# Will this change to a Trainium2 kernel pass its check?

The kernel runs 3 model parts in a row (eva02, sana, gemma270) on the 8 cores of one Trainium2 chip. It is written with Tile and Bass and kept as a source tree under src/, which a build step joins into one file. The check builds it, runs it in the instruction-level simulator with the race detector on, and compares the outputs with a reference. The source before the change passes.

## The change

~~~diff
--- a/src/eva02/layer.py
+++ b/src/eva02/layer.py
@@ -72,7 +72,7 @@
     rope.combine(m, L, "k", 1, 4, act)
     norm_in.turn_weight_parts(m, L, "v", 7, act)
     m.preload("Exp")
-def rest(m, L, cols, rows, with_half, beside_norm):
+def rest(m, L, cols, rows, with_half, beside_norm, at_end):
     clear_old(m, L)
     marks = project.project(m, L)
     project.moments(m, L, marks)
@@ -84,14 +84,16 @@
     L.zh_at, L.zhT_at = {}, {}
     hidden.normalize(m, L, 1)
     ffn.begin_down(m, rows, 2)
-    beside_norm()
+    back = beside_norm()
     warm.keep(m, 6, 3, L.half_at[1])
     hidden.turned(m, L, 1, cols, (4, 5, 6), (m.act, m.dve, m.act))
+    back()
     hidden.normalize(m, L, 0)
     own_turned = lambda half: half == 0 and hidden.turned(m, L, 0, cols, (7, 4, 5), (m.act, m.dve, m.act))
     marks = ffn.down(m, L, 1, 0, own_turned)
     part_at = pair.send_sums(m, "part", L.part_peer, L.part, C.SPANS, marks, 0)
     m.stream.hold("s_q0", part_at)
     marks = ffn.down(m, L, 0, 2)
+    at_end()
     L.y_at = pair.finish(m, L.x1, L.part_peer, part_at, L.y, C.SPANS, marks, 2, with_half)
 
--- a/src/eva02/project.py
+++ b/src/eva02/project.py
@@ -10,7 +10,6 @@
         a, b = half * 512, half * 512 + 512
         dense.begin(m, half, 512, rows.row("eva02_b_o", a, b), (0, m.const["eye"], L.own[:, a:b]))
     beside()
-    warm.keep(m, 6, 6)
 def project(m, L):
     marks = []
     views = [m.stream.use(f"e_o{i}") for i in range(3)]
--- a/src/gemma270/cache.py
+++ b/src/gemma270/cache.py
@@ -1,11 +1,13 @@
 from src.common import turn
 from src.gemma270 import config as C
 GROUPS = [(b, t, min(t + 4, C.TILES)) for b in range(C.SEQS) for t in range(0, C.TILES, 4)]
-def turn_keys(m, L, group, bank, lane):
+def turn_keys(m, L, group, bank):
     b, t0, t1 = GROUPS[group]
     sources = [L.k[:, b, t, f, :] for t in range(t0, t1) for f in range(2)]
     done = turn.blocks(m, bank, sources, [L.kv_at["k", b]])
     src = m.psum.half_words(bank, len(sources) * 128)
     dst = L.k[:, b, t0:t1, :, :].rearrange("p t f e -> p (t f e)")
-    L.keys_at = getattr(L, "keys_at", []) + [turn.out_plain(m, lane, dst, src, bank, done)]
+    def back(lane):
+        L.keys_at = getattr(L, "keys_at", []) + [turn.out_plain(m, lane, dst, src, bank, done)]
+    return back
 
--- a/src/sana/layer.py
+++ b/src/sana/layer.py
@@ -1,26 +1,31 @@
 from src.common import pair, warm
 from src.sana import config as C, ffn, mix, norm_in, project, qkv
-def to_norm(m, L, cols, rows, beside_norm, beside_state):
+def to_shares(m, L, cols, rows, beside_norm):
     L.m1.close(C.EPS)
-    qkv.begin(m, rows)
+    qkv.begin(m, rows, ("k", 2), ("v", 0))
     beside_norm()
-    warm.keep(m, 7, 2, L.m1.joined)
+    warm.keep(m, 3, 4)
     norm_in.turned(m, L, cols)
     m.dve.mark(m.nc.vector.memset(L.part, 0.0))
     qkv.keys(m, L, rows)
     qkv.values(m, L, rows)
     qkv.state(m, L)
-    got = mix.trade(m, L)
-    mix.total(m, L, got)
+    L.shares_at = mix.trade(m, L)
+def from_shares(m, L, cols, rows, beside_state, beside_norm):
+    mix.total(m, L, L.shares_at)
     qkv.queries(m, L, cols)
     beside_state()
-    warm.keep(m, 7, 6)
     project.begin(m, L, rows, 0, 1)
     mix.shares(m, L, lambda: project.begin(m, L, rows, 2))
     ffn.clear_old(m, L)
     project.project(m, L)
-def from_norm(m, L, cols, rows):
+    back = beside_norm()
+    warm.keep(m, 1, 3)
+    project.close(m, L)
+    warm.keep(m, 1, 2, L.m2.joined)
     project.turned(m, L, cols)
+    back()
+    m.stream.hold("s_down1", L.peer_at)
     ffn.up(m, L, cols)
     part_at = pair.send_sums(m, "s_part", L.part_peer, L.sent, C.SPANS, ffn.down(m, L, rows, 1, 4), 4)
     L.y_at = pair.finish(m, L.x1, L.part_peer, part_at, L.y, C.SPANS, ffn.down(m, L, rows, 0, 0), 0)
--- a/src/sana/project.py
+++ b/src/sana/project.py
@@ -1,5 +1,5 @@
 from concourse import mybir
-from src.common import dense, turn, warm
+from src.common import dense, turn
 from src.common.norm import Moments
 from src.sana import config as C
 OP = mybir.AluOpType
@@ -20,9 +20,8 @@
         m.act.wait(L.m2.piece(c, m.psum.bank(bank, C.CHUNK), done))
         L.x1_at.append(m.act.mark(m.nc.scalar.copy(L.x1[:, a:b], m.psum.bank(bank, C.CHUNK))))
         m.bank_free(L.x1_at[-1], bank)
-    warm.keep(m, 1, 4)
+def close(m, L):
     L.m2.close(C.EPS)
-    warm.keep(m, 1, 2, L.m2.joined)
 def turned(m, L, cols):
     m.act.wait(cols.ready)
     m.dve.wait(cols.ready, *L.x1_at)
--- a/src/sana/qkv.py
+++ b/src/sana/qkv.py
@@ -7,8 +7,8 @@
 OPEN = [("k", 0), ("k", 1), ("k", 2), ("v", 0)]
 def term(rows, n, c):
     return rows.row(f"sana_b_{n}", c * C.CHUNK, (c + 1) * C.CHUNK)
-def begin(m, rows):
-    for n, c in OPEN:
+def begin(m, rows, *which):
+    for n, c in which:
         dense.begin(m, BANKS[n] + c, C.CHUNK, term(rows, n, c))
 def chunk(m, L, rows, n, c):
     w = m.stream.use(f"s_{n}{c}")
--- a/src/schedule.py
+++ b/src/schedule.py
@@ -1,5 +1,5 @@
 from concourse import mybir
-from src.common import consts, order
+from src.common import consts, order, warm
 from src.common.arena import Shelf
 from src.common.exchange import Exchange
 from src.common.machine import Machine
@@ -8,7 +8,7 @@
 from src.eva02.plan import Plan as EvaPlan, loads as eva_loads
 from src.gemma270 import cache, layer as gemma, tables as gemma_tables
 from src.gemma270.plan import Plan as GemmaPlan, cols as gemma_cols, load_cache, loads as gemma_loads
-from src.sana import layer as sana, norm_in
+from src.sana import layer as sana, norm_in, qkv as sana_qkv
 from src.sana.plan import Plan as SanaPlan, loads as sana_loads
 EVA_COLS = [("eva02_g_m", 8), ("eva02_b_m", 8), ("eva02_g_hid", 11), ("eva02_b_hid", 11), ("eva02_b_q", 1), ("eva02_b_k", 1), ("eva02_b_v", 1)]
 SANA_COLS = [("sana_g_a", 9), ("sana_b_a", 9), ("sana_g_m", 9), ("sana_b_m", 9), ("sana_b_q", 9), ("sana_b_mup", 12)]
@@ -59,35 +59,40 @@
         load_cache(m, G, "k", E.early_free)
         load_cache(m, G, "v", [], [0])
         m.sp.wait(hello)
-        turn_keys = lambda groups, banks, lane=m.act: [cache.turn_keys(m, G, n, bank, lane) for n, bank in zip(groups, banks)]
-        project.trade(m, E, rows, lambda: turn_keys((0, 1, 2, 3), (2, 3, 4, 5), m.dve))
+        def turn_keys(groups, banks, *lanes):
+            back = [cache.turn_keys(m, G, n, bank) for n, bank in zip(groups, banks)]
+            return lambda: [write(lane) for write, lane in zip(back, lanes)]
+        project.trade(m, E, rows, lambda: turn_keys((0, 1), (2, 3), m.dve, m.act)())
+        scols.turn(4)
+        gcols.turn(5)
         m.sp.wait(E.recv_at)
         m.stream.issue(upto="e_down3")
-        scols.turn(3)
-        gcols.turn(4)
-        eva02.rest(m, E, cols, rows, lambda half, mark: norm_in.moments(m, S, half, mark), lambda: turn_keys([4], [7]))
+        with_half = lambda half, mark: norm_in.moments(m, S, half, mark)
+        at_end = lambda: (sana_qkv.begin(m, rows, ("k", 0), ("k", 1)), warm.keep(m, 6, 3))
+        eva02.rest(m, E, cols, rows, with_half, lambda: turn_keys([2], [7], m.act), at_end)
         load_cache(m, G, "v", [E.own_free], [1])
         m.stream.issue(upto="s_up0")
-    with m.section("sana"):
+    with m.section("sana_shares"):
         m.preload("Gelu_apprx_tanh")
         there = []
         def beside_norm():
             there.append(m.exchange.to_first("y0", y0_all, E.y, E.y_at))
-            turn_keys((5, 6), (6, 7))
-        def beside_state():
-            turn_keys((7, 8, 9), (4, 5, 3), m.dve)
-            gemma_tables.build(m, G, gcols)
-        sana.to_norm(m, S, scols, rows, beside_norm, beside_state)
-        m.stream.issue()
+            turn_keys((3, 4), (6, 7), m.act, m.act)()
+        sana.to_shares(m, S, scols, rows, beside_norm)
+        m.stream.issue(upto="s_up0")
     with tc.manual_schedule(engines={mybir.EngineType.SP}):
-        last_sections(m, E, S, G, scols, rows, outs, there, y0_all, y1_all)
-def last_sections(m, E, S, G, scols, rows, outs, there, y0_all, y1_all):
+        last_sections(m, E, S, G, scols, gcols, rows, turn_keys, outs, there, y0_all, y1_all)
+def last_sections(m, E, S, G, scols, gcols, rows, turn_keys, outs, there, y0_all, y1_all):
     nc, wait = m.nc, m.exchange
     with m.section("y0_there"):
         wait.await_at_first(there[0], y0_all)
+        wait.pass_after(wait.sent["shares"], y0_all)
     store(nc, m.pid, outs[0], y0_all, E.y)
-    with m.section("sana_ffn"):
-        sana.from_norm(m, S, scols, rows)
+    with m.section("sana_state"):
+        beside_state = lambda: gemma_tables.build(m, G, gcols)
+        sana.from_shares(m, S, scols, rows, beside_state, lambda: turn_keys([5], [7], m.act))
+        m.stream.issue()
+        turn_keys((6, 7, 8, 9), (3, 7, 4, 5), m.act, m.dve, m.act, m.dve)()
     with m.section("gemma270_scores"):
         m.preload("Exp")
         there.append(wait.to_first("y1", y1_all, S.y, S.y_at))
~~~

## Review

Starting point: the diff splits the sana section in src/schedule.py, moves the key turns between banks 2 to 7, and divides the stream issue at s_up0. How does src/schedule.py order the sections, the stream issues, the loads and the SP engine before the change?

~~~text
$ cat -n src/schedule.py | sed -n '15,94p'
15	ROWS = [("eva02_b_gate", 0, 0), ("sana_b_o", 0, 1344), ("eva02_b_up", 32, 0), ("sana_b_mdown", 32, 1344)]
16	ROWS += [("sana_b_k", 64, 0), ("sana_b_v", 64, 1152), ("eva02_b_o", 96, 0), ("eva02_b_down", 96, 1024)]
17	def store(nc, pid, out, sent, own, a=0, b=128):
18	    if a == 0:
19	        nc.sync.dma_start(out=order.blocks(out[:, :])[0], in_=own)
20	    target = out[:, :].rearrange("(p s) d -> p s d", s=8)
21	    source = sent.rearrange("(s p) d -> p s d", s=8)
22	    nc.sync.dma_start(out=target[a:b, 1:8], in_=source[a:b, 1:8], cond=pid == 0)
23	def program(tc, ins, outs):
24	    nc = tc.nc
25	    y0_all = nc.dram_tensor("y0_all", [1024, 1024], outs[0].dtype)[:, :]
26	    y1_all = nc.dram_tensor("y1_all", [1024, 1152], outs[0].dtype)[:, :]
27	    m = Machine(tc, ins)
28	    m.stream, m.exchange = Stream(m), Exchange(m)
29	    m.stream.plan(eva_loads(ins) + sana_loads(ins) + gemma_loads(ins))
30	    E = EvaPlan(m)
31	    S = SanaPlan(m, E.y)
32	    G = GemmaPlan(m, S.y)
33	    shelf = Shelf(m.sbuf, "c", "const")
34	    consts.place(m, shelf)
35	    cols = consts.Columns(m, shelf, "e", EVA_COLS)
36	    scols = consts.Columns(m, shelf, "s", SANA_COLS)
37	    gcols = consts.Columns(m, shelf, "g", gemma_cols())
38	    rows = consts.Rows(m, shelf, 2496)
39	    strided = consts.Strided(m, shelf, "eva02_g_a", "eva02_b_a")
40	    with m.section("eva02"):
41	        consts.load(m, m.act)
42	        tokens.load_all(m, E, lambda: strided.load(m.sp))
43	        consts.build(m)
44	        for x in (cols, scols, gcols):
45	            x.clear()
46	        cols.load(m.sp)
47	        eva02.begin(m, E)
48	        eva02.fill(m, E)
49	        rows.clear()
50	        eva02.projections(m, E, cols, strided)
51	        hello = m.exchange.hello(E.arm_at["k", 1])
52	        attend.run(m, E)
53	        m.preload("Silu")
54	        small = [lambda: rows.load(m.sp, ROWS), lambda: scols.load(m.sp), lambda: gcols.load(m.sp), lambda: tokens.load_own(m, E)]
55	        for load, upto in zip(small, ("e_gate0", "e_up0", "e_gate1", "e_up1")):
56	            m.stream.issue(upto=upto)
57	            load()
58	        m.stream.issue(upto="e_up2")
59	        load_cache(m, G, "k", E.early_free)
60	        load_cache(m, G, "v", [], [0])
61	        m.sp.wait(hello)
62	        turn_keys = lambda groups, banks, lane=m.act: [cache.turn_keys(m, G, n, bank, lane) for n, bank in zip(groups, banks)]
63	        project.trade(m, E, rows, lambda: turn_keys((0, 1, 2, 3), (2, 3, 4, 5), m.dve))
64	        m.sp.wait(E.recv_at)
65	        m.stream.issue(upto="e_down3")
66	        scols.turn(3)
67	        gcols.turn(4)
68	        eva02.rest(m, E, cols, rows, lambda half, mark: norm_in.moments(m, S, half, mark), lambda: turn_keys([4], [7]))
69	        load_cache(m, G, "v", [E.own_free], [1])
70	        m.stream.issue(upto="s_up0")
71	    with m.section("sana"):
72	        m.preload("Gelu_apprx_tanh")
73	        there = []
74	        def beside_norm():
75	            there.append(m.exchange.to_first("y0", y0_all, E.y, E.y_at))
76	            turn_keys((5, 6), (6, 7))
77	        def beside_state():
78	            turn_keys((7, 8, 9), (4, 5, 3), m.dve)
79	            gemma_tables.build(m, G, gcols)
80	        sana.to_norm(m, S, scols, rows, beside_norm, beside_state)
81	        m.stream.issue()
82	    with tc.manual_schedule(engines={mybir.EngineType.SP}):
83	        last_sections(m, E, S, G, scols, rows, outs, there, y0_all, y1_all)
84	def last_sections(m, E, S, G, scols, rows, outs, there, y0_all, y1_all):
85	    nc, wait = m.nc, m.exchange
86	    with m.section("y0_there"):
87	        wait.await_at_first(there[0], y0_all)
88	    store(nc, m.pid, outs[0], y0_all, E.y)
89	    with m.section("sana_ffn"):
90	        sana.from_norm(m, S, scols, rows)
91	    with m.section("gemma270_scores"):
92	        m.preload("Exp")
93	        there.append(wait.to_first("y1", y1_all, S.y, S.y_at))
94	        gemma.to_scores(m, G, S.y_at)
~~~

The lines show eva02 issuing the stream up to s_up0, then sana issuing the rest at line 81 before SP turns manual at line 82; the change puts the last m.stream.issue() inside the manual block. From m.stream.hold and m.stream.issue in the diff: how does src/common/stream.py place slots, order issues and apply holds?

~~~text
$ cat -n src/common/stream.py | sed -n '1,80p'
1	from src.common import arena
2	from src.common.arena import BF16
3	def ktiles(w, a, b, rows=None):
4	    lo, hi = rows or (0, w.shape[0])
5	    return w[lo:hi, a:b].rearrange("(k p) n -> p k n", p=128)
6	class Load:
7	    def __init__(self, name, parts):
8	        self.name, self.parts = name, parts
9	        self.ready = self.freed = self.slot = None
10	        self.after = ()
11	class Stream:
12	    def __init__(self, m):
13	        self.m = m
14	        ring = m.sbuf.place("ring", [128, arena.SLOTS, arena.SLOT_BYTES // 2], BF16, "ring", 0)
15	        self.slots = [ring[:, i, :] for i in range(arena.SLOTS)]
16	        self.sems = [m.tc.alloc_semaphore(f"slot{i}") for i in range(arena.SLOTS)]
17	        self.level = [0] * arena.SLOTS
18	        self.loads, self.issued, self.by_name = [], 0, {}
19	    def plan(self, loads):
20	        for load in loads:
21	            i = len(self.loads)
22	            load.slot = i % arena.SLOTS
23	            self.level[load.slot] += 16 * len(load.parts)
24	            load.ready = (self.sems[load.slot], self.level[load.slot], None)
25	            self.loads.append(load)
26	            self.by_name[load.name] = load
27	    def view(self, load, part):
28	        at, shape, _ = load.parts[part]
29	        n = 1
30	        for d in shape[1:]:
31	            n *= d
32	        flat = self.slots[load.slot][0 : shape[0], at : at + n]
33	        return flat if len(shape) == 2 else flat.rearrange("p (a b) -> p a b", b=shape[2])
34	    def use(self, name, part=0):
35	        load = self.by_name[name]
36	        self.m.pe.wait(load.ready)
37	        return self.view(load, part)
38	    def use_all(self, name, n):
39	        load = self.by_name[name]
40	        self.m.pe.wait(load.ready)
41	        tiles = sum(shape[1] for _, shape, _ in load.parts)
42	        return self.slots[load.slot][:, 0 : tiles * n].rearrange("p (k n) -> p k n", n=n)
43	    def done(self, name, mark):
44	        self.by_name[name].freed = mark
45	    def hold(self, name, *marks):
46	        self.by_name[name].after = marks
47	    def issue(self, upto=None):
48	        lane = self.m.sp
49	        while self.issued < len(self.loads):
50	            i = self.issued
51	            load = self.loads[i]
52	            if i >= arena.SLOTS:
53	                lane.wait(self.loads[i - arena.SLOTS].freed)
54	            lane.wait(*load.after)
55	            for part, (_, _, source) in enumerate(load.parts):
56	                lane.e.dma_start(out=self.view(load, part), in_=source).then_inc(self.sems[load.slot], 16)
57	            self.issued += 1
58	            if load.name == upto:
59	                return
~~~

Still from m.stream and m.section in the diff hunks of src/schedule.py: how does src/common/machine.py define section, bank_free, mark, wait and preload?

~~~text
$ cat -n src/common/machine.py | sed -n '1,80p'
1	from contextlib import contextmanager
2	from concourse import mybir
3	from src.common import arena
4	class Lane:
5	    def __init__(self, tc, engine, name):
6	        self.e = engine
7	        self.sem = tc.alloc_semaphore(f"{name}_count")
8	        self.n, self.seen, self.section = 0, {}, None
9	    def enter(self, section):
10	        self.n, self.section = 0, section
11	        self.seen = {k: v for k, v in self.seen.items() if k[1] is None}
12	    def mark(self, inst):
13	        inst.then_inc(self.sem, 1)
14	        self.n += 1
15	        return (self.sem, self.n, self.section)
16	    @property
17	    def so_far(self):
18	        return (self.sem, self.n, self.section)
19	    def wait(self, *marks):
20	        for m in marks:
21	            if isinstance(m, list):
22	                self.wait(*m)
23	            elif m is not None and m[2] in (None, self.section):
24	                sem, value, section = m
25	                key = (id(sem), section)
26	                if self.seen.get(key, 0) < value:
27	                    self.e.wait_ge(sem, value)
28	                    self.seen[key] = value
29	class Batch:
30	    def __init__(self, tc, name):
31	        self.sem = tc.alloc_semaphore(name)
32	        self.n = 0
33	    def add(self, lane, out, in_):
34	        lane.e.dma_start(out=out, in_=in_).then_inc(self.sem, 16)
35	        self.n += 16
36	    @property
37	    def all(self):
38	        return (self.sem, self.n, None)
39	class Machine:
40	    def __init__(self, tc, ins):
41	        nc = tc.nc
42	        self.tc, self.nc, self.ins = tc, nc, ins
43	        self.pe = Lane(tc, nc.tensor, "pe")
44	        self.act = Lane(tc, nc.scalar, "act")
45	        self.dve = Lane(tc, nc.vector, "dve")
46	        self.pool = Lane(tc, nc.gpsimd, "pool")
47	        self.sp = Lane(tc, nc.sync, "sp")
48	        self.lanes = (self.pe, self.act, self.dve, self.pool, self.sp)
49	        self.sbuf = arena.Sbuf(nc)
50	        self.psum = arena.Psum(nc)
51	        self.const = {}
52	        self.stream = None
53	        self.exchange = None
54	    @contextmanager
55	    def section(self, name):
56	        done = {}
57	        for lane in self.lanes:
58	            lane.enter(name)
59	        self.psum.free = [None] * 8
60	        before = {i.name for i in self.nc.all_instructions()}
61	        with self.tc.tile_critical(name=name, done=done):
62	            self.also, self.named = {}, []
63	            yield self
64	            body = [i for i in self.nc.all_instructions() if i.name not in before]
65	            mine = [*self.sbuf.touched(body), self.psum.t[:], *self.named]
66	            for lane in self.lanes[:4]:
67	                if lane.n:
68	                    done[(lane.sem, lane.n)] = mine
69	            for (sem, value, _), tensors in self.also.items():
70	                done[(sem, value)] = tensors
71	    def preload(self, function):
72	        self.nc.scalar.preload_act_table(getattr(mybir.ActivationFunctionType, function))
73	    def bank_wait(self, bank):
74	        self.pe.wait(self.psum.free[bank])
75	    def bank_free(self, mark, *banks):
76	        for b in banks:
77	            self.psum.free[b] = mark
~~~

Stream.issue stops where the load just issued has the name upto (lines 57-59), and eva02 line 70 already passes s_up0; a second call would run past it, and a freed of None is skipped by Lane.wait (line 23). Which loads follow s_up0, how many slots exist, and where are done and peer_at set?

~~~text
$ grep -rnE 'SLOTS|stream\.(done|hold|issue|use_all|plan)|peer_at|def loads|Load\(|sent\[|\.to_first|pass_after' src
src/sana/mix.py:12:    m.stream.hold("s_up1", L.state_at)
src/sana/project.py:19:        m.stream.done(f"s_o{c}", done)
src/sana/project.py:31:    L.peer_at = m.exchange.to_peer("s_hT", L.hT_peer, L.hT, [L.h2T_at[5], L.h2T_at[8]])
src/sana/plan.py:34:def loads(ins):
src/sana/plan.py:39:            out.append(Load(f"s_{n}{c}", [(0, [128, C.KT, C.CHUNK], ktiles(w[n], c * C.CHUNK, (c + 1) * C.CHUNK))]))
src/sana/plan.py:41:        out.append(Load(f"s_up{c}", [(0, [128, C.KT, b - a], ktiles(w["mup"], a, b))]))
src/sana/plan.py:43:        out.append(Load(f"s_down{i}", [(0, [128, 3, C.D], ktiles(w["mdown"][i * 384 : (i + 1) * 384, :], 0, C.D))]))
src/sana/plan.py:45:    out.append(Load("s_down3", tail))
src/sana/ffn.py:17:            ready = lambda k: L.h2T_at[k] if g == 0 else L.peer_at
src/sana/ffn.py:20:                m.stream.done(f"s_up{c}", done)
src/sana/ffn.py:30:    views = [m.stream.use_all(f"s_down{i}", C.D) for i in range(4)]
src/sana/ffn.py:38:        m.stream.done(f"s_down{i}", marks[2])
src/sana/qkv.py:17:    m.stream.done(f"s_{n}{c}", done)
src/sana/qkv.py:48:        m.stream.done(f"s_q{c}", done)
src/schedule.py:29:    m.stream.plan(eva_loads(ins) + sana_loads(ins) + gemma_loads(ins))
src/schedule.py:56:            m.stream.issue(upto=upto)
src/schedule.py:58:        m.stream.issue(upto="e_up2")
src/schedule.py:65:        m.stream.issue(upto="e_down3")
src/schedule.py:70:        m.stream.issue(upto="s_up0")
src/schedule.py:75:            there.append(m.exchange.to_first("y0", y0_all, E.y, E.y_at))
src/schedule.py:81:        m.stream.issue()
src/schedule.py:93:        there.append(wait.to_first("y1", y1_all, S.y, S.y_at))
src/schedule.py:105:        wait.pass_after(G.all_at, y1_all)
src/common/arena.py:5:SLOT_BYTES, SLOTS = 7168, 15
src/common/arena.py:8:    "ring": SLOT_BYTES * SLOTS,
src/common/stream.py:14:        ring = m.sbuf.place("ring", [128, arena.SLOTS, arena.SLOT_BYTES // 2], BF16, "ring", 0)
src/common/stream.py:15:        self.slots = [ring[:, i, :] for i in range(arena.SLOTS)]
src/common/stream.py:16:        self.sems = [m.tc.alloc_semaphore(f"slot{i}") for i in range(arena.SLOTS)]
src/common/stream.py:17:        self.level = [0] * arena.SLOTS
src/common/stream.py:22:            load.slot = i % arena.SLOTS
src/common/stream.py:52:            if i >= arena.SLOTS:
src/common/stream.py:53:                lane.wait(self.loads[i - arena.SLOTS].freed)
src/common/exchange.py:33:        self.sent[name] = (here, m.nc.gpsimd.remote_dma_broadcast_local_sem_inc, None)
src/common/exchange.py:46:        self.sent[name] = (here, self.PAIR_ENGINES, None)
src/common/exchange.py:58:        self.sent[name] = (here, ENGINES, None)
src/common/exchange.py:67:    def pass_after(self, mark, whole):
src/common/pair.py:10:        m.bank_free(sent[-1], base + i)
src/gemma270/tables.py:5:    dve.wait(cols.ready, m.exchange.sent["mix"])
src/gemma270/plan.py:51:def loads(ins):
src/gemma270/plan.py:54:        Load("g_q0", [(0, [128, 5, 640], ktiles(w["q"], 0, 640))]),
(58 lines in all)
~~~

The Stream lines show that done sets freed at program-writing time and that holds count only if set before the issue. From loads as sana_loads, imported in src/schedule.py from src/sana/plan.py: in what order do the sana loads come?

~~~text
$ cat -n src/sana/plan.py | sed -n '1,70p'
1	from src.common.arena import BF16, FP32, Shelf, region_start
2	from src.common.stream import Load, ktiles
3	from src.sana import config as C
4	Y0_AT = 27904
5	class Plan:
6	    def __init__(self, m, y0):
7	        self.y0 = y0
8	        assert y0.tensor.manual_sbuf_range[0] == region_start("work") + Y0_AT
9	        w = Shelf(m.sbuf, "s", "work")
10	        self.z = w.put("z", [128, C.D], BF16)
11	        self.hT = w.put("hT", [128, C.KT, 128], BF16)
12	        self.x1 = w.put("x1", [128, C.D], FP32)
13	        self.mix = w.put("mix", [128, C.D], BF16)
14	        self.mixT = w.put("mixT", [128, C.KT, 128], BF16)
15	        self.part = w.put("part", [128, 8 * C.SHARE], FP32)
16	        self.total = w.put("total", [128, C.SHARE], BF16)
17	        self.den = w.put("den", [128, 4, C.GROUPS], FP32)
18	        self.shelf = w
19	        mark = w.at + 1024
20	        w2 = Shelf(m.sbuf, "s", "work", mark)
21	        self.k = w2.put("k", [128, C.D], BF16)
22	        self.v = w2.put("v", [128, C.HEADS, C.WITH_SUM], BF16)
23	        self.qT = w2.put("qT", [128, C.KT, 128], BF16)
24	        assert w2.at <= Y0_AT, w2.at
25	        w3 = Shelf(m.sbuf, "s", "work", mark)
26	        self.hidT = w3.put("hidT", [128, 2, C.HID_KT, 128], BF16)
27	        self.y = w3.put("y", [128, C.D], BF16)
28	        self.sent = w3.put("sent", [128, C.D], BF16)
29	        assert w3.at <= Y0_AT, w3.at
30	        self.hT_peer = m.exchange.box("s_hT_peer", [128, C.KT, 128], BF16)
31	        self.part_peer = m.exchange.box("s_part_peer", [128, C.D], BF16)
32	        self.shares = m.exchange.box("s_shares", [128, 8, C.SHARE], FP32)
33	        self.state = m.exchange.box("s_state", [128, 8 * C.SHARE], BF16)
34	def loads(ins):
35	    w = {k: ins["sana_w_" + k] for k in ("q", "k", "v", "o", "mup", "mdown")}
36	    out = []
37	    for n in "kvqo":
38	        for c in range(C.CHUNKS):
39	            out.append(Load(f"s_{n}{c}", [(0, [128, C.KT, C.CHUNK], ktiles(w[n], c * C.CHUNK, (c + 1) * C.CHUNK))]))
40	    for c, (a, b) in enumerate(C.UP):
41	        out.append(Load(f"s_up{c}", [(0, [128, C.KT, b - a], ktiles(w["mup"], a, b))]))
42	    for i in range(3):
43	        out.append(Load(f"s_down{i}", [(0, [128, 3, C.D], ktiles(w["mdown"][i * 384 : (i + 1) * 384, :], 0, C.D))]))
44	    tail = [(0, [128, 2, C.D], ktiles(w["mdown"][1152:1408, :], 0, C.D)), (2 * C.D, [128, 1, C.D], ktiles(w["mdown"][C.HID - 128 :, :], 0, C.D))]
45	    out.append(Load("s_down3", tail))
46	    return out
~~~

SLOTS is 15, and src/sana/plan.py orders the sana loads k, v, q, o, up, down, with up0 the stop name. The grep pointed to src/gemma270/plan.py line 51. How many gemma loads follow, so which of them lands 15 places after an s_q or s_o load that to_shares leaves unused?

~~~text
$ cat -n src/gemma270/plan.py | sed -n '10,75p'
10	        self.k = s.place("g_k", [128, C.SEQS, C.TILES, 2, 128], BF16, "early", 0)
11	        self.v = s.place("g_v", [128, C.SEQS, C.TILES, 2, 128], BF16, "early", 17408)
12	        w = Shelf(s, "g", "work", 33792)
13	        self.one_plus = w.put("one_plus", [128, 20], FP32)
14	        self.gain = w.put("gain", [128, 5, 2], FP32)
15	        self.rot = w.put("rot", [128, 2, 5, 2], FP32)
16	        self.xT = w.put("xT", [128, C.KT, 2], FP32)
17	        self.sq = w.put("sq", [128, 80], FP32)
18	        self.rstd = w.put("rstd", [128, 5], FP32)
19	        self.diag = w.put("diag", [128, 6, 16], FP32)
20	        self.tmp = w.put("tmp", [128, 80], FP32)
21	        self.h = w.put("h", [128, C.KT, 2], BF16)
22	        self.xsq = w.put("xsq", [128, C.KT, 10], FP32)
23	        self.qkv = w.put("qkv", [128, 12, 2], FP32)
24	        self.a = w.put("a", [128, 5, 2, 2], FP32)
25	        self.b = w.put("b", [128, 5, 2, 2], FP32)
26	        self.q16 = w.put("q16", [128, 2, 2, 4], BF16)
27	        self.k16 = w.put("k16", [128, 2, 2], BF16)
28	        self.s = w.put("s", [128, 2, C.TILES + 1, 4], FP32)
29	        self.p = w.put("p", [128, 2, C.TILES + 1, 4], BF16)
30	        self.peak = w.put("peak", [128, 8], BF16)
31	        self.diag16 = w.put("diag16", [128, 8], BF16)
32	        self.top = w.put("top", [128, 8], FP32)
33	        self.sums = w.put("sums", [128, 8], FP32)
34	        self.fresh = w.put("fresh", [128, 2, 2, 4], FP32)
35	        self.mix = w.put("mix", [128, 8, 2], BF16)
36	        self.y = w.put("y", [128, C.KT, 2], FP32)
37	        self.xm = w.put("xm", [128, C.KT, 2], FP32)
38	        self.h2 = w.put("h2", [128, C.KT, C.TOKENS], BF16)
39	        self.gelu = w.put("gelu", [128, 2, C.TOKENS], FP32)
40	        self.hid = w.put("hid", [128, 2, C.TOKENS], BF16)
41	        self.part = w.put("part", [128, C.KT, C.TOKENS], FP32)
42	        self.fin = w.put("fin", [128, C.KT, C.TOKENS], FP32)
43	        self.xs = w.put("xs", [128, C.KT, C.TOKENS], FP32)
44	        self.xrow = w.put("xrow", [128, C.D], FP32)
45	        self.rows = w.put("rows", [128, C.D], BF16)
46	        self.all = m.exchange.box("g_all", [128, 8, C.KT, 2], FP32)
47	        self.parts = m.exchange.box("g_parts", [128, 8, C.KT * C.TOKENS], FP32)
48	def cols():
49	    n = lambda x: "gemma270_" + x
50	    return [(n("g_a"), 5), (n("g_a2"), 5), (n("g_m"), 5), (n("g_m2"), 5), (n("g_qn"), 2), (n("g_kn"), 2), (n("cos"), 1), (n("sin"), 1)]
51	def loads(ins):
52	    w = {k: ins["gemma270_w_" + k] for k in ("q", "k", "v", "o", "gate", "up", "down")}
53	    return [
54	        Load("g_q0", [(0, [128, 5, 640], ktiles(w["q"], 0, 640))]),
55	        Load("g_q1k", [(0, [128, 5, 384], ktiles(w["q"], 640, 1024)), (1920, [128, 5, 256], ktiles(w["k"], 0, 256))]),
56	        Load("g_vg", [(0, [128, 5, 256], ktiles(w["v"], 0, 256)), (1280, [128, 5, 256], ktiles(w["gate"], 0, 256))]),
57	        Load("g_o0", [(0, [128, 5, 640], ktiles(w["o"], 0, 640, (0, 640)))]),
58	        Load("g_o1d", [(0, [128, 3, 640], ktiles(w["o"], 0, 640, (640, 1024))), (1920, [128, 2, 640], ktiles(w["down"], 0, 640))]),
59	        Load("g_up", [(0, [128, 5, 256], ktiles(w["up"], 0, 256))]),
60	    ]
61	def load_cache(m, L, n, after, seqs=range(C.SEQS)):
62	    m.sp.wait(*after)
63	    L.kv_at = getattr(L, "kv_at", {})
64	    for b in seqs:
65	        batch = Batch(m.tc, f"cache_{n}{b}")
66	        src = m.ins[f"gemma270_{n}_past"][bass.ds(m.pid + 8 * b, 1), 0, :, :].squeeze(0)
67	        batch.add(m.sp, getattr(L, n)[:, b, :, :, :].rearrange("p t f e -> p t (f e)"), src.rearrange("(t p) e -> p t e", p=128))
68	        L.kv_at[n, b] = batch.all
~~~

From C.CHUNKS and C.UP in src/sana/plan.py lines 38 and 40, whose values the plan lines did not show: how many chunks and up loads are there, so that the place of each load after s_up0 can be counted?

~~~text
$ grep -rnE = src/sana/config.py
1:D, HID, HEADS, HEAD = 1152, 2880 // 2, 36, 32
2:EPS, MIX_EPS = 1e-5, 1e-6
3:KT = D // 128
4:CHUNK = 384
5:CHUNKS = D // CHUNK
6:SPANS = tuple((c * CHUNK, (c + 1) * CHUNK) for c in range(CHUNKS))
7:UP = [(a, min(a + CHUNK, HID)) for a in range(0, HID, CHUNK)]
8:HID_KT = -(-HID // 128)
9:OLD = 128 * HID_KT - HID
10:WITH_SUM = HEAD + 1
11:GROUPS = HEADS // 4
12:STATE = GROUPS * WITH_SUM
13:SHARE = -(-STATE // 8)
14:Y_WIDTH = 1024
~~~

From qkv.begin in the diff and the grep hits at src/sana/qkv.py lines 17 and 48: where do keys, values, state and queries set freed for the s_k, s_v and s_q slots, which banks do they take, and which marks do they wait on?

~~~text
$ cat -n src/sana/qkv.py | sed -n '1,60p'
1	from concourse import mybir
2	from src.common import dense
3	from src.sana import config as C
4	ACT = mybir.ActivationFunctionType
5	OP = mybir.AluOpType
6	BANKS = {"k": 0, "v": 3}
7	OPEN = [("k", 0), ("k", 1), ("k", 2), ("v", 0)]
8	def term(rows, n, c):
9	    return rows.row(f"sana_b_{n}", c * C.CHUNK, (c + 1) * C.CHUNK)
10	def begin(m, rows):
11	    for n, c in OPEN:
12	        dense.begin(m, BANKS[n] + c, C.CHUNK, term(rows, n, c))
13	def chunk(m, L, rows, n, c):
14	    w = m.stream.use(f"s_{n}{c}")
15	    bias = None if (n, c) in OPEN else term(rows, n, c)
16	    done = dense.group(m, BANKS[n] + c, C.CHUNK, lambda k: L.hT[:, k, :], lambda k: w[:, k, :], range(C.KT), bias, lambda k: L.hT_at[k], first=bias is not None)
17	    m.stream.done(f"s_{n}{c}", done)
18	    return done
19	def keys(m, L, rows):
20	    for c in range(C.CHUNKS):
21	        m.act.wait(chunk(m, L, rows, "k", c))
22	        mark = m.act.mark(m.nc.scalar.activation(L.k[:, c * C.CHUNK : (c + 1) * C.CHUNK], m.psum.bank(c, C.CHUNK), ACT.Relu, bias=m.const["zero"][:, 0:1]))
23	        m.bank_free(mark, c)
24	    L.k_at = mark
25	def values(m, L, rows):
26	    m.dve.mark(m.nc.vector.memset(L.v[:, :, C.HEAD : C.WITH_SUM], 1.0))
27	    for c in range(C.CHUNKS):
28	        m.dve.wait(chunk(m, L, rows, "v", c))
29	        src = m.psum.bank(3 + c, C.CHUNK).rearrange("p (h e) -> p h e", e=C.HEAD)
30	        mark = m.dve.mark(m.nc.vector.tensor_copy(L.v[:, c * 12 : (c + 1) * 12, 0 : C.HEAD], src))
31	        m.bank_free(mark, 3 + c)
32	    L.v_at = mark
33	def state(m, L):
34	    m.pe.wait(L.k_at, L.v_at)
35	    m.bank_wait(6)
36	    for h in range(C.HEADS):
37	        g, j = divmod(h, 4)
38	        out = m.psum.bank(6)[32 * j : 32 * j + 32, g * C.WITH_SUM : (g + 1) * C.WITH_SUM]
39	        inst = m.nc.tensor.matmul(out, L.k[:, h * 32 : h * 32 + 32], L.v[:, h, :], start=True, stop=True)
40	    m.dve.wait(m.pe.mark(inst))
41	    L.part_at = m.dve.mark(m.nc.vector.tensor_copy(L.part[:, 0 : C.STATE], m.psum.bank(6, C.STATE)))
42	    m.bank_free(L.part_at, 6)
43	def queries(m, L, cols):
44	    L.qT_at = []
45	    for c in range(C.CHUNKS):
46	        w = m.stream.use(f"s_q{c}")
47	        done = dense.turned(m, c, lambda k, t: w[:, k, t * 128 : (t + 1) * 128], lambda k: L.hT[:, k, :], range(3), range(C.KT))
48	        m.stream.done(f"s_q{c}", done)
49	        m.act.wait(done, cols.ready)
50	        for t in range(3):
51	            src = m.psum.bank(c)[:, t * 128 : (t + 1) * 128]
52	            mark = m.act.mark(m.nc.scalar.activation(L.qT[:, c * 3 + t, :], src, ACT.Relu, bias=cols.col("sana_b_q", c * 3 + t), scale=1.0))
53	        m.bank_free(mark, c)
54	        L.qT_at.append(mark)
~~~

HID 1440 by 384 gives four up loads: from k0 as place 0, up0 is 12, up3 15, down3 19, g_q0 20, g_q1k 21, g_up 25; places 21 to 25 follow q0, q1, q2, o0, o1, and qkv.queries (q0 to q2) and project (o0, o1) set their freed after the second issue. How does the simulator's detector classify unordered increments and accesses?

~~~text
$ grep -rnE '[Ss]emaphore race|[Dd]ata race|race_detect|RaceDetect|[Rr]ace condition|sem.*race|race.*sem' lib/concourse
(library or docs, not printed)
~~~

The grep pointed to lib/concourse/race_detector.pyi line 112, class RaceDetector, but its lines did not show the classification. Which callbacks of that class cover increments and waits on one semaphore, and how are unordered increments named?

~~~text
$ cat -n lib/concourse/race_detector.pyi | sed -n '108,187p'
(library or docs, not printed)
~~~

From sana.from_shares, which calls mix.total and mix.shares, and the grep hit at src/sana/mix.py line 12, the hold on s_up1: what does the SP engine or another lane wait for in trade and total?

~~~text
$ cat -n src/sana/mix.py | sed -n '1,40p'
1	from concourse import mybir
2	from src.common import turn
3	from src.sana import config as C
4	OP = mybir.AluOpType
5	def trade(m, L):
6	    return m.exchange.spread("shares", L.shares, L.part, [L.part_at], rearrange="R p (S c) -> S p R c")
7	def total(m, L, got):
8	    m.dve.wait(got)
9	    with m.nc.allow_low_precision("the sum is fp32, the result is a matmul operand"):
10	        inst = m.nc.vector.tensor_reduce(L.total, L.shares.rearrange("p r c -> p c r"), mybir.AxisListType.X, OP.add)
11	    L.state_at = m.exchange.spread("state", L.state, L.total, [m.dve.mark(inst)], repeat="R p c -> S p (R c)")
12	    m.stream.hold("s_up1", L.state_at)
13	def shares(m, L, behind):
14	    v, t = m.nc.vector, m.nc.tensor
15	    m.pe.wait(L.state_at, L.qT_at)
16	    inst = [None] * 4
17	    for j in range(4):
18	        m.bank_wait(j)
19	    for g in range(C.GROUPS):
20	        for j in range(4):
21	            rows, at = slice(32 * j, 32 * j + 32), slice(g * C.WITH_SUM, (g + 1) * C.WITH_SUM)
22	            inst[j] = t.matmul(m.psum.bank(j)[:, at], L.qT[rows, g, :], L.state[rows, at], start=True, stop=True)
23	    done = [m.pe.mark(i) for i in inst]
24	    sums = m.psum.banks(0, 4)[:, :, 0 : C.STATE].rearrange("p j (g e) -> p j g e", e=C.WITH_SUM)
25	    m.dve.wait(*done)
26	    m.dve.wait(m.dve.mark(v.tensor_scalar(L.den, sums[:, :, :, C.HEAD], C.MIX_EPS, None, OP.add)))
27	    m.dve.wait(m.dve.mark(v.reciprocal(L.den, L.den)))
28	    out = L.mix.rearrange("p (g j e) -> p j g e", j=4, e=C.HEAD)
29	    L.mixT_at = []
30	    for bank, lane, a, b in ((4, m.act, 0, 4), (5, m.dve, 4, 9)):
31	        over = L.den[:, :, a:b].unsqueeze(3).to_broadcast([128, 4, b - a, C.HEAD])
32	        mark = m.dve.mark(v.tensor_tensor(out[:, :, a:b, :], sums[:, :, a:b, 0 : C.HEAD], over, OP.mult))
33	        turned = turn.blocks(m, bank, [L.mix[:, k * 128 : (k + 1) * 128] for k in range(a, b)], [mark])
34	        src = m.psum.half_words(bank, (b - a) * 128).rearrange("p (k t) -> p k t", t=128)
35	        L.mixT_at += [turn.out_plain(m, lane, L.mixT[:, a:b, :], src, bank, turned)] * (b - a)
36	    m.bank_free(mark, 0, 1, 2, 3)
37	    behind()
~~~

The stub declares update_semaphore without saying how it names unordered increments, and mix.total puts the state exchange on a DVE mark (line 11) and holds s_up1, which SP issues, for L.state_at (line 12). From that stub class: do the docs say whether a DMA write or a semaphore increment into an unread slot is reported first, and does one queue order its writes?

~~~text
$ grep -rnE '[Rr]ace detector|RaceCondition|[Ss]emaphore race|data race|race.*(increment|semaphore|queue)|(same|one) (DMA )?queue.*(order|FIFO)|increments?.*(unordered|not ordered|racy|race)' docs
(library or docs, not printed)
~~~

The docs hit on DMA engines, line 425, showed that descriptors of one queue on one SDMA engine start in order but an earlier write need not have finished when a later one completes; whether a write or an increment is reported first was not shown. Does the check stop at the unguarded reuse of the s_q0 slot?

## Verdict

1. The change splits sana into sana_shares and sana_state. queries, which sets freed for s_q0 to s_q2 (src/sana/qkv.py:48), and project.project, which sets it for s_o, move to sana_state. 2. eva02 already issues through s_up0 (src/schedule.py:70). The new sana_shares call passes s_up0 again. Stream.issue tests the name of the load just issued (src/common/stream.py:58), so s_up0 cannot match again; everything through g_up is issued there, and the last m.stream.issue() is empty. 3. With k0 as place 0, HID 1440 in steps of 384 gives up0 to up3 at 12 to 15, down0 to down3 at 16 to 19, g_q0 at 20, g_q1k at 21. With SLOTS 15, g_q1k reuses place 6, s_q0. 4. Before, the issue followed to_norm with queries inside, so line 53 waited for PE's mark. Now freed is None and Lane.wait skips it (src/common/machine.py:23). up3 to g_q0 still wait for k0 to v2. 5. SP's g_q1k write is unordered with PE's reads in queries: a data race. Places 22 to 25 repeat it for q1, q2, o0, o1. 6. The increments also share s_q0's slot semaphore; the memory write likely is reported first. 7. The holds on s_up1 and s_down1 come after those issues and do nothing. 8. Open, lighter: the moved key turns' banks, warm.keep banks, pass_after and SP order against the exchanges were not read.

Forecast: data race.

## The check

~~~text
tile_stack_eva02_sana_gemma270.py: 43 modules, 2023 lines
E   concourse.bass_interp.WorkerRaceCondition: Worker process crashed during simulation: 1 (exit code 1), 2 (exit code 1), 3 (exit code 1), 4 (exit code 1), 5 (exit code 1), 6 (exit code 1), 7 (exit code 1), 8 (exit code 1)
E   Worker 1 raised bass_rust.RaceCondition: Single-core race (core 0)
E   WRITE(timed_kernel/ring_94) without proper synchronization with prior op READ(timed_kernel/ring_94) which is PE instruction #1076, but this WRITE is only synchronized with PE instructions through #1039. The current op is SDMA packets on HWDGE queue of SP (qSPDynamicHW) engines 0,1,2,3,4,5,6,7,8,9,10,11,12,13,14,15 (#86 on engine 0).
E   Prior Instruction I-3497 :  PE Matmult wait:S[pe_count]>=142 out=[dt.float32@banks_set:[[4096, 128], [1, 128]]] in=[dt.bfloat16@timed_kernel/s_hT_142_set:[[1152, 128], [1, 128]], dt.bfloat16@timed_kernel/ring_94_set+17920:[[53760, 128], [1, 128]]] start_tensor_calc=True stop_tensor_calc=False tile_size=(128, 128) tile_position=(0, 0)  layer=timed_kernel
E   Current Instruction I-3460 :  SP DMACopy out=[dt.bfloat16@timed_kernel/ring_94_set+17920:[[53760, 128], [384, 5], [1, 384]]] in=[dt.bfloat16@gemma270_w_q_set+640:[[1024, 128], [131072, 5], [1, 384]]] queue=qSPDynamicHW mode=Copy oob_is_err=True cce_op=AluOpType.bypass single_packet=False ant_dge_precooked=True  update:S[slot5]+=16 layer=timed_kernel
E   Prior READ AP: PhysicalAccessPattern(ap=[[53760, 128], [1, 128]], offset=17920, dtype=dt.bfloat16, dynamic_ap_info=None, memref='timed_kernel/ring_94', memsetref='timed_kernel/ring_94_set', shape_register=None, bass_ap=None)
E   Current WRITE AP: PhysicalAccessPattern(ap=[[53760, 128], [384, 5], [1, 384]], offset=17920, dtype=dt.bfloat16, dynamic_ap_info=None, memref='timed_kernel/ring_94', memsetref='timed_kernel/ring_94_set', shape_register=None, bass_ap=None)
E   Shadow view of prior READ:1417
E   Shadow view of current WRITE:1531
E   Prior Instruction Traceback:
E     File "test_sim_stack_eva02_sana_gemma270.py", line 1161, in test_tile_stack_eva02_sana_gemma270
E       _rtest()
E     File "test_sim_stack_eva02_sana_gemma270.py", line 867, in test_tile_stack_eva02_sana_gemma270
E       _ret = tile_stack_eva02_sana_gemma270_kernel(tc, ins, outs)
E     File "src/main.py:12, in tile_stack_eva02_sana_gemma270_kernel
E       schedule__program(tc, ins, outs)
E     File "src/schedule.py:84, in schedule__program
E       schedule__last_sections(m, E, S, G, scols, gcols, rows, turn_keys, outs, there, y0_all, y1_all)
E     File "src/schedule.py:93, in schedule__last_sections
E       sana_layer__from_shares(m, S, scols, rows, beside_state, lambda: turn_keys([5], [7], m.act))
E     File "src/sana/layer.py:16, in sana_layer__from_shares
E       sana_qkv__queries(m, L, cols)
E     File "src/sana/qkv.py:47, in sana_qkv__queries
E       done = common_dense__turned(m, c, lambda k, t: w[:, k, t * 128 : (t + 1) * 128], lambda k: L.hT[:, k, :], range(3), range(sana_config__KT))
E     File "src/common/dense.py:26, in common_dense__turned
E       inst = m.nc.tensor.matmul(out, w, rhs(k), start=j == 0, stop=j == len(ks) - 1)
E   Current Instruction Traceback:
E     File "test_sim_stack_eva02_sana_gemma270.py", line 1161, in test_tile_stack_eva02_sana_gemma270
E       _rtest()
E     File "test_sim_stack_eva02_sana_gemma270.py", line 867, in test_tile_stack_eva02_sana_gemma270
E       _ret = tile_stack_eva02_sana_gemma270_kernel(tc, ins, outs)
E     File "src/main.py:12, in tile_stack_eva02_sana_gemma270_kernel
E       schedule__program(tc, ins, outs)
E     File "src/schedule.py:82, in schedule__program
E       m.stream.issue(upto="s_up0")
E     File "src/common/stream.py:56, in issue
E       lane.e.dma_start(out=self.view(load, part), in_=source).then_inc(self.sems[load.slot], 16)
E   caused by RuntimeError: in instruction I-3460: OpDebugInfo(OpDebugInfoData { op_name: None, tensorizer_id: None, filename: Some("tile_stack_eva02_sana_gemma270.py"), lineno: Some(269), bass_funcname: Some("common_stream__Stream.issue"), kernel_name: Some("test_tile_stack_eva02_sana_gemma270:timed_kernel"), 
E   (The other workers' errors are in this exception's `raised`, and on stderr.)
1 failed
~~~

## Finding the cause

The run raised RaceCondition: SP's g_q1k write in slot 5 from src/schedule.py line 82 against PE's read in src/sana/qkv.py line 47. From the docs hit at docs/trainium-docs/programming-models/02-tile.md line 135: does a section's entry make SP wait for the earlier section's PE reads, whose marks Lane.wait drops?

~~~text
$ cat -n docs/trainium-docs/programming-models/02-tile.md | sed -n '118,150p'
(library or docs, not printed)
~~~

From the same SP queue named in the message: which SP instructions stand in the changed src/schedule.py ahead of and behind the last m.stream.issue(), so that a later stop for the sana_shares issue can be weighed?

~~~text
$ cat -n src/schedule.py | sed -n '58,118p'
58	        m.stream.issue(upto="e_up2")
59	        load_cache(m, G, "k", E.early_free)
60	        load_cache(m, G, "v", [], [0])
61	        m.sp.wait(hello)
62	        def turn_keys(groups, banks, *lanes):
63	            back = [cache.turn_keys(m, G, n, bank) for n, bank in zip(groups, banks)]
64	            return lambda: [write(lane) for write, lane in zip(back, lanes)]
65	        project.trade(m, E, rows, lambda: turn_keys((0, 1), (2, 3), m.dve, m.act)())
66	        scols.turn(4)
67	        gcols.turn(5)
68	        m.sp.wait(E.recv_at)
69	        m.stream.issue(upto="e_down3")
70	        with_half = lambda half, mark: norm_in.moments(m, S, half, mark)
71	        at_end = lambda: (sana_qkv.begin(m, rows, ("k", 0), ("k", 1)), warm.keep(m, 6, 3))
72	        eva02.rest(m, E, cols, rows, with_half, lambda: turn_keys([2], [7], m.act), at_end)
73	        load_cache(m, G, "v", [E.own_free], [1])
74	        m.stream.issue(upto="s_up0")
75	    with m.section("sana_shares"):
76	        m.preload("Gelu_apprx_tanh")
77	        there = []
78	        def beside_norm():
79	            there.append(m.exchange.to_first("y0", y0_all, E.y, E.y_at))
80	            turn_keys((3, 4), (6, 7), m.act, m.act)()
81	        sana.to_shares(m, S, scols, rows, beside_norm)
82	        m.stream.issue(upto="s_up0")
83	    with tc.manual_schedule(engines={mybir.EngineType.SP}):
84	        last_sections(m, E, S, G, scols, gcols, rows, turn_keys, outs, there, y0_all, y1_all)
85	def last_sections(m, E, S, G, scols, gcols, rows, turn_keys, outs, there, y0_all, y1_all):
86	    nc, wait = m.nc, m.exchange
87	    with m.section("y0_there"):
88	        wait.await_at_first(there[0], y0_all)
89	        wait.pass_after(wait.sent["shares"], y0_all)
90	    store(nc, m.pid, outs[0], y0_all, E.y)
91	    with m.section("sana_state"):
92	        beside_state = lambda: gemma_tables.build(m, G, gcols)
93	        sana.from_shares(m, S, scols, rows, beside_state, lambda: turn_keys([5], [7], m.act))
94	        m.stream.issue()
95	        turn_keys((6, 7, 8, 9), (3, 7, 4, 5), m.act, m.dve, m.act, m.dve)()
96	    with m.section("gemma270_scores"):
97	        m.preload("Exp")
98	        there.append(wait.to_first("y1", y1_all, S.y, S.y_at))
99	        gemma.to_scores(m, G, S.y_at)
100	    with m.section("y1_there"):
101	        wait.await_at_first(there[1], y1_all)
102	    store(nc, m.pid, outs[1], y1_all, S.y, 0, 80)
103	    with m.section("gemma270_values"):
104	        gemma.from_scores(m, G)
105	    with m.section("gemma270_rest"):
106	        m.preload("Gelu_apprx_tanh")
107	        gemma.rest(m, G)
108	        wait.settle()
109	    with m.section("tokens_there"):
110	        wait.pass_after(G.all_at, y1_all)
111	    store(nc, m.pid, outs[1], y1_all, S.y, 80, 128)
112	    nc.sync.dma_start(out=outs[2][:, :], in_=G.rows[0:16, :])
~~~

From m.stream.hold("s_down1", L.peer_at) in the diff and to_peer at src/sana/project.py line 31: which engine sends in src/common/exchange.py, what mark does to_peer return, and does SP wait there for anything that the remaining loads feed?

~~~text
$ cat -n src/common/exchange.py | sed -n '1,80p'
1	from concourse.replica_groups import get_cc_xor_peer_info, get_hbm_peer
2	from src.common.arena import FP32, WIDTH
3	ARMS, CORES = 128, 8
4	ENGINES = 8
5	def route_to_first(logical):
6	    peer = get_cc_xor_peer_info(logical, logical % CORES)
7	    mask, kept = peer.peer_dma_mask, 0
8	    for bit in range(16):
9	        if mask >> bit & 1 and kept.bit_count() < ENGINES:
10	            kept |= 1 << bit
11	    assert kept.bit_count() == ENGINES
12	    return peer.peer_pid, peer.peer_routing_id, kept
13	class Exchange:
14	    PAIR_ENGINES = 16
15	    def __init__(self, m):
16	        self.m = m
17	        self.at = 0
18	        self.sent = {}
19	    def box(self, name, shape, dtype):
20	        n = WIDTH[dtype]
21	        for d in shape[1:]:
22	            n *= d
23	        t = self.m.sbuf.place(name, shape, dtype, "mail", self.at)
24	        self.at += -(-n // 32) * 32
25	        return t
26	    def semaphores(self, name):
27	        return self.m.tc.alloc_semaphore(f"{name}_there"), self.m.tc.alloc_semaphore(f"{name}_here")
28	    def spread(self, name, out, in_, after, **pattern):
29	        m = self.m
30	        there, here = self.semaphores(name)
31	        m.pool.wait(*after)
32	        m.nc.gpsimd.remote_dma_broadcast_einops(out, in_, remote_sem=there, local_sem=here, **pattern)
33	        self.sent[name] = (here, m.nc.gpsimd.remote_dma_broadcast_local_sem_inc, None)
34	        return (there, 16, None)
35	    def hello(self, after):
36	        out = self.box("hello", [128, 8, 2], FP32)
37	        return self.spread("hello", out, self.m.const["zero"][:, 0:2], [after], repeat="R p c -> S p R c")
38	    def to_peer(self, name, out, in_, after):
39	        m, g = self.m, self.m.nc.gpsimd
40	        there, here = self.semaphores(name)
41	        m.pool.wait(*after)
42	        for arm in g.switch_core_id(n=ARMS):
43	            peer = get_hbm_peer(arm.pa)
44	            assert peer.peer_dma_mask.bit_count() == self.PAIR_ENGINES
45	            g.remote_dma(out, in_, there, here, peer.peer_pid, peer.peer_routing_id, peer.peer_dma_mask)
46	        self.sent[name] = (here, self.PAIR_ENGINES, None)
47	        return (there, self.PAIR_ENGINES, None)
48	    def to_first(self, name, whole, in_, after):
49	        m, g = self.m, self.m.nc.gpsimd
50	        there, here = self.semaphores(name)
51	        m.pool.wait(*after)
52	        for arm in g.switch_core_id(n=ARMS):
53	            rank = arm.logical % CORES
54	            if rank:
55	                g.remote_dma(whole[rank * 128 : (rank + 1) * 128, :], in_, there, here, *route_to_first(arm.logical))
56	            else:
57	                g.sem_inc(here, ENGINES)
58	        self.sent[name] = (here, ENGINES, None)
59	        m.named.append(whole)
60	        return there
61	    def await_at_first(self, there, whole):
62	        m, s = self.m, self.m.nc.sync
63	        total = (CORES - 1) * ENGINES
64	        s.wait_ge(there, (m.pid == 0) * total)
65	        s.clobber_nop([s.lower_ap(whole)])
66	        m.also[m.sp.mark(s.nop())] = [whole]
67	    def pass_after(self, mark, whole):
68	        m, s = self.m, self.m.nc.sync
69	        m.sp.wait(mark)
70	        s.keepalive_nop([s.lower_ap(whole)])
71	        m.also[m.sp.mark(s.nop())] = [whole]
72	    def settle(self, *arrivals):
73	        self.m.pool.wait(*self.sent.values(), *arrivals)
~~~

From pair.send_sums and pair.finish, called in from_shares ahead of the last m.stream.issue(): does src/common/pair.py put any wait on SP that needs s_down1 or a later load, which would block the queue before those loads go out?

~~~text
$ cat -n src/common/pair.py | sed -n '1,40p'
1	from concourse import mybir
2	OP = mybir.AluOpType
3	def send_sums(m, name, box, tile, spans, marks, base):
4	    sent = []
5	    for i, (a, b) in enumerate(spans):
6	        lane = (m.act, m.dve)[i % 2]
7	        lane.wait(marks[i])
8	        copy = m.nc.scalar.copy if lane is m.act else m.nc.vector.tensor_copy
9	        sent.append(lane.mark(copy(tile[:, a:b], m.psum.bank(base + i, b - a))))
10	        m.bank_free(sent[-1], base + i)
11	    return m.exchange.to_peer(name, box, tile, sent)
12	def finish(m, x, box, box_at, y, spans, marks, base, with_span=lambda i, mark: None):
13	    v, out = m.nc.vector, []
14	    m.dve.wait(box_at)
15	    m.dve.wait(m.dve.mark(v.tensor_tensor(x, x, box, OP.add)))
16	    for i, (a, b) in enumerate(spans):
17	        m.dve.wait(marks[i])
18	        out.append(m.dve.mark(v.tensor_tensor(y[:, a:b], m.psum.bank(base + i, b - a), x[:, a:b], OP.add)))
19	        m.bank_free(out[-1], base + i)
20	        with_span(i, out[-1])
21	    return out
~~~

The exchange and pair lines answer the SP question: senders sit on Pool, pair waits on ACT and DVE, and SP's wait on sent shares precedes sana_state. Does the check pass once the sana_shares issue stops at s_down0, ahead of the s_down1 hold?

The message names SP's write of g_q1k (gemma270_w_q from column 640) into ring offset 17920, slot 5, unordered with PE's matmul read of s_q0 in qkv.queries, line 47. eva02 had already issued through s_up0, so the new m.stream.issue(upto="s_up0") in sana_shares, src/schedule.py line 82, never meets its stop name and issues everything to g_up. At that point queries has not been traced, so s_q0's freed is None; Stream.issue line 53 passes it to Lane.wait, which skips it. The hold on s_down1, set later in from_shares, also comes too late. Stopping at s_down0 leaves s_down1 and the later loads to the m.stream.issue() in sana_state, where queries and project have set their marks.

~~~diff
--- a/src/schedule.py
+++ b/src/schedule.py
@@ -79,7 +79,7 @@
             there.append(m.exchange.to_first("y0", y0_all, E.y, E.y_at))
             turn_keys((3, 4), (6, 7), m.act, m.act)()
         sana.to_shares(m, S, scols, rows, beside_norm)
-        m.stream.issue(upto="s_up0")
+        m.stream.issue(upto="s_down0")
     with tc.manual_schedule(engines={mybir.EngineType.SP}):
         last_sections(m, E, S, G, scols, gcols, rows, turn_keys, outs, there, y0_all, y1_all)
 def last_sections(m, E, S, G, scols, gcols, rows, turn_keys, outs, there, y0_all, y1_all):
~~~

The check likely passes: s_up3 and s_down0 wait for s_k0 and s_k1 inside sana_shares, s_down1 waits for peer_at, g_q1k to g_up wait for the marks of queries and project, and SP's wait on the sent shares covers the remaining s_k and s_v slots.

~~~text
tile_stack_eva02_sana_gemma270.py: 43 modules, 2023 lines
Relative error of output 0 in the simulator: 4.547e-03
Relative error of output 1 in the simulator: 8.879e-01
Relative error of output 2 in the simulator: 9.088e-01
E   AssertionError: relative error 8.878840e-01 > 2e-2 in output 1
E   assert 0.8878839638256115 < 0.02
1 failed
~~~

The race is gone, output 0 is within tolerance, and output 1 is off by 8.879e-01. The diff opens v0, bank 3 by BANKS in qkv.py, and then calls warm.keep(m, 3, 4) in to_shares: does keep in src/common/warm.py, imported by src/schedule.py, write the bank of its first number with start=True?

~~~text
$ cat -n src/common/warm.py | sed -n '1,40p'
1	def keep(m, bank, count, *after):
2	    m.pe.wait(*after)
3	    m.bank_wait(bank)
4	    for _ in range(count):
5	        inst = m.nc.tensor.matmul(m.psum.bank(bank), m.const["hot"][:, 0, :], m.const["spare_row"], start=True, stop=True)
6	    m.bank_free(m.pe.mark(inst), bank)
~~~

From dense.begin in the qkv hunk of the diff: how do begin and group in src/common/dense.py open a bank, keep its bias and wait for its release, so that a second writer between the two calls can be judged?

~~~text
$ cat -n src/common/dense.py | sed -n '1,40p'
1	def group(m, bank, cols, lhs, rhs, tiles, bias=None, ready=lambda k: None, first=True, last=True):
2	    t = m.nc.tensor
3	    out = m.psum.bank(bank, cols)
4	    if first:
5	        m.bank_wait(bank)
6	    for i, k in enumerate(tiles):
7	        m.pe.wait(ready(k))
8	        inst = t.matmul(out, lhs(k), rhs(k), start=first and i == 0, stop=last and bias is None and i == len(tiles) - 1, skip_group_check=not first)
9	    if bias is not None:
10	        hot, row = bias
11	        inst = t.matmul(out, hot, row, start=False, stop=last)
12	    return m.pe.mark(inst)
13	def begin(m, bank, cols, *terms):
14	    m.bank_wait(bank)
15	    (hot, row), *others = terms
16	    m.nc.tensor.matmul(m.psum.bank(bank, cols), hot, row, start=True, stop=False, skip_group_check=True)
17	    for at, lhs, rhs in others:
18	        m.nc.tensor.matmul(m.psum.bank(bank)[:, at : at + rhs.shape[1]], lhs, rhs, start=False, stop=False, skip_group_check=True)
19	def turned(m, bank, lhs, rhs, tiles, ks, ready=lambda k: None):
20	    m.bank_wait(bank)
21	    for i, tile in enumerate(tiles):
22	        for j, k in enumerate(ks):
23	            m.pe.wait(ready(k))
24	            w = lhs(k, tile)
25	            out = m.psum.bank(bank)[0 : w.shape[1], i * 128 : (i + 1) * 128]
26	            inst = m.nc.tensor.matmul(out, w, rhs(k), start=j == 0, stop=j == len(ks) - 1)
27	    return m.pe.mark(inst)
~~~

From norm_in.turned, called in to_shares right behind warm.keep(m, 3, 4): which banks does src/sana/norm_in.py write and free between the opening of k0, k1, k2, v0 and their use in keys and values?

~~~text
$ cat -n src/sana/norm_in.py | sed -n '1,50p'
1	from src.common import turn
2	from src.common.norm import Moments
3	from src.sana import config as C
4	def moments(m, L, half, after):
5	    if half == 0:
6	        L.m1 = Moments(m, L.shelf, "s_m1", 3)
7	        L.m1.piece(2, L.y0[:, 0:128], after)
8	    L.m1.piece(half, L.y0[:, half * 512 : half * 512 + 512], after)
9	def turned(m, L, cols):
10	    m.act.wait(cols.ready)
11	    m.dve.wait(cols.ready)
12	    pieces = [((0, 1, 2, 3), 4, m.act), ((4, 5, 6, 7), 5, m.dve)]
13	    L.hT_at = turn.normalized(
14	        m, L.m1, L.y0, L.z, L.hT, pieces, lambda k: cols.col("sana_g_a", k), lambda k: cols.col("sana_b_a", k), [(0, 8)]
15	    )
~~~

keep writes its bank with start=True (warm.py line 5), so warm.keep(m, 3, 4) overwrites the bias that begin put in bank 3 for v0. From warm.keep(m, 1, 3) and turn_keys([5], [7]) in from_shares: does src/sana/project.py leave anything open in bank 1 or 7 there?

~~~text
$ cat -n src/sana/project.py | sed -n '1,40p'
1	from concourse import mybir
2	from src.common import dense, turn
3	from src.common.norm import Moments
4	from src.sana import config as C
5	OP = mybir.AluOpType
6	BANKS = (6, 7, 0)
7	def begin(m, L, rows, *chunks):
8	    for c in chunks:
9	        a, b = c * C.CHUNK, (c + 1) * C.CHUNK
10	        spans = [(lo, hi) for lo, hi in ((a, min(b, C.Y_WIDTH)), (C.Y_WIDTH, b)) if lo < hi]
11	        y = [(lo - a, m.const["eye"], L.y0[:, lo % C.Y_WIDTH : lo % C.Y_WIDTH + hi - lo]) for lo, hi in spans]
12	        dense.begin(m, BANKS[c], C.CHUNK, rows.row("sana_b_o", a, b), *y)
13	def project(m, L):
14	    L.m2, L.x1_at = Moments(m, L.shelf, "s_m2", C.CHUNKS), []
15	    for c, bank in enumerate(BANKS):
16	        w = m.stream.use(f"s_o{c}")
17	        a, b = c * C.CHUNK, (c + 1) * C.CHUNK
18	        done = dense.group(m, bank, C.CHUNK, lambda k: L.mixT[:, k, :], lambda k: w[:, k, :], range(C.KT), None, lambda k: L.mixT_at[k], first=False)
19	        m.stream.done(f"s_o{c}", done)
20	        m.act.wait(L.m2.piece(c, m.psum.bank(bank, C.CHUNK), done))
21	        L.x1_at.append(m.act.mark(m.nc.scalar.copy(L.x1[:, a:b], m.psum.bank(bank, C.CHUNK))))
22	        m.bank_free(L.x1_at[-1], bank)
23	def close(m, L):
24	    L.m2.close(C.EPS)
25	def turned(m, L, cols):
26	    m.act.wait(cols.ready)
27	    m.dve.wait(cols.ready, *L.x1_at)
28	    pieces = [((0, 1, 2), 4, m.act), ((3, 4, 5), 5, m.dve), ((6, 7, 8), 6, m.act)]
29	    L.h2T_at = turn.normalized(m, L.m2, L.x1, L.z, L.hT, pieces, lambda k: cols.col("sana_g_m", k), lambda k: cols.col("sana_b_m", k))
30	    L.peer_at = m.exchange.to_peer("s_hT", L.hT_peer, L.hT, [L.h2T_at[5], L.h2T_at[8]])
~~~

From const["hot"] and spare_row in warm.py line 5 and keep in the diff: what does the overwriting matmul put in bank 3 (how spare_row is filled), and which banks do the calls of keep take across the tree, so that a bank can be chosen for to_shares?

~~~text
$ grep -rnE 'spare_row|warm\.keep|def normalized|bank_wait|"hot"' src
src/sana/mix.py:18:        m.bank_wait(j)
src/sana/layer.py:7:    warm.keep(m, 3, 4)
src/sana/layer.py:23:    warm.keep(m, 1, 3)
src/sana/layer.py:25:    warm.keep(m, 1, 2, L.m2.joined)
src/sana/qkv.py:35:    m.bank_wait(6)
src/schedule.py:71:        at_end = lambda: (sana_qkv.begin(m, rows, ("k", 0), ("k", 1)), warm.keep(m, 6, 3))
src/common/turn.py:6:    m.bank_wait(bank)
src/common/turn.py:30:def normalized(m, moments, x, z, out, pieces, scale, bias, again=()):
src/common/warm.py:3:    m.bank_wait(bank)
src/common/warm.py:5:        inst = m.nc.tensor.matmul(m.psum.bank(bank), m.const["hot"][:, 0, :], m.const["spare_row"], start=True, stop=True)
src/common/machine.py:73:    def bank_wait(self, bank):
src/common/consts.py:20:    c["hot"] = shelf.put("hot", [128, 4, 128], BF16)
src/common/consts.py:21:    c["spare_row"] = c["hot"].rearrange("p a b -> p (a b)")
src/common/consts.py:34:    hot = c["hot"]
src/common/consts.py:59:        return self.m.const["hot"][:, part // 32, :], self.t[:, col + a : col + b]
src/common/consts.py:87:        m.bank_wait(bank)
src/common/dense.py:5:        m.bank_wait(bank)
src/common/dense.py:14:    m.bank_wait(bank)
src/common/dense.py:20:    m.bank_wait(bank)
src/gemma270/project.py:9:    m.bank_wait(2)
src/gemma270/rms.py:12:    m.bank_wait(bank)
src/gemma270/rms.py:27:    m.bank_wait(bank)
src/gemma270/ffn.py:25:        m.bank_wait(bank)
src/gemma270/ffn.py:41:    m.bank_wait(7)
src/gemma270/ffn.py:67:        m.bank_wait(base + bank)
src/gemma270/attend.py:9:    m.bank_wait(6)
src/gemma270/attend.py:24:    m.bank_wait(3)
src/gemma270/attend.py:31:    m.bank_wait(7)
src/gemma270/attend.py:45:    m.bank_wait(0)
src/gemma270/attend.py:50:    m.bank_wait(1)
src/gemma270/qkv.py:8:    m.bank_wait(0)
src/gemma270/qkv.py:21:    m.bank_wait(3)
src/eva02/norm_in.py:37:    m.bank_wait(bank)
src/eva02/norm_in.py:51:    m.bank_wait(bank)
src/eva02/norm_in.py:78:    m.bank_wait(bank)
src/eva02/norm_in.py:89:    m.bank_wait(bank)
src/eva02/layer.py:23:    warm.keep(m, 7, 6, m.const["hot_at"])
src/eva02/layer.py:28:        warm.keep(m, 7, count)
src/eva02/layer.py:88:    warm.keep(m, 6, 3, L.half_at[1])
src/eva02/rope.py:16:        m.bank_wait(bank)
(48 lines in all)
~~~

spare_row is the hot tile itself (consts.py lines 20 and 21); src/sana/project.py frees bank 7 with x1 before turn_keys([5], [7]), and bank 1 is none of its BANKS. From src/common/turn.py line 30: does normalized use other banks than 4 and 5 for norm_in.turned, and in which order?

~~~text
$ cat -n src/common/turn.py | sed -n '1,60p'
1	from concourse import mybir
2	OP = mybir.AluOpType
3	ACT = mybir.ActivationFunctionType
4	def blocks(m, bank, sources, after=()):
5	    m.pe.wait(m.const["eye_at"], *after)
6	    m.bank_wait(bank)
7	    out = m.psum.half_words(bank)
8	    for i, src in enumerate(sources):
9	        n = src.shape[1]
10	        inst = m.nc.tensor.transpose(out[0:n, i * 128 : i * 128 + src.shape[0]], src, m.const["eye"][0 : src.shape[0], 0 : src.shape[0]])
11	    return m.pe.mark(inst)
12	def out_scaled(m, lane, bank, pieces, after):
13	    lane.wait(after)
14	    marks = []
15	    for at, dst, scale, bias, *rows in pieces:
16	        src = m.psum.half_words(bank)[rows[0] if rows else slice(0, 128), at : at + dst.shape[1]]
17	        if lane is m.act:
18	            inst = m.nc.scalar.activation(dst, src, ACT.Identity, bias=bias, scale=scale)
19	        else:
20	            inst = m.nc.vector.tensor_scalar(dst, src, scale, bias, OP.mult, OP.add)
21	        marks.append(lane.mark(inst))
22	    m.bank_free(marks[-1], bank)
23	    return marks
24	def out_plain(m, lane, dst, src, bank, after):
25	    lane.wait(after)
26	    inst = m.nc.scalar.copy(dst, src) if lane is m.act else m.nc.vector.tensor_copy(dst, src)
27	    mark = lane.mark(inst)
28	    m.bank_free(mark, bank)
29	    return mark
30	def normalized(m, moments, x, z, out, pieces, scale, bias, again=()):
31	    marks, done = {}, []
32	    for ks, _, _ in pieces:
33	        cols = slice(ks[0] * 128, ks[-1] * 128 + 128)
34	        done.append(moments.rows(z[:, cols], x[:, cols]))
35	    for (ks, bank, lane), ready in zip(pieces, done):
36	        turned = blocks(m, bank, [z[:, k * 128 : (k + 1) * 128] for k in ks], [ready])
37	        places = [(i, k) for i, k in enumerate(ks)] + [(ks.index(b), k) for b, k in again if b in ks]
38	        got = out_scaled(m, lane, bank, [(i * 128, out[:, k, :], scale(k), bias(k)) for i, k in places], turned)
39	        marks |= {k: mark for (_, k), mark in zip(places, got)}
40	    return [marks[k] for k in sorted(marks)]
~~~

The answer is no other bank: norm_in.turned passes banks 4 and 5, and blocks waits for each bank's release before it writes. Banks 0 to 3 hold the opened k and v groups, banks 6 and 7 the keys under turn. Does the check pass when the warming matmuls of to_shares use bank 5 instead of the open bank 3?

The assertion names output 1, relative error 8.879e-01 against 2e-2, with output 0 correct. In to_shares, qkv.begin opens ("v", 0) in bank 3 (BANKS["v"] is 3) with a start=True bias matmul and leaves no bank_free mark. The change then calls warm.keep(m, 3, 4), whose matmuls write the full bank 3 with start=True (src/common/warm.py line 5) from the hot tile. Both writes are PE's, and this run reported no race. qkv.values then skips the bias for v0, as it is in OPEN, and adds its products to the warming result. v0 thus loses its bias and gains the hot products, which go through the state into output 1. Formerly the call used bank 7.

~~~diff
--- a/src/sana/layer.py
+++ b/src/sana/layer.py
@@ -4,7 +4,7 @@
     L.m1.close(C.EPS)
     qkv.begin(m, rows, ("k", 2), ("v", 0))
     beside_norm()
-    warm.keep(m, 3, 4)
+    warm.keep(m, 5, 4)
     norm_in.turned(m, L, cols)
     m.dve.mark(m.nc.vector.memset(L.part, 0.0))
     qkv.keys(m, L, rows)
~~~

The check likely passes, with output 1 back within tolerance: the v0 bias stays in bank 3, and bank 5 is closed at that place, its next writer being the PE turn in norm_in.turned, which follows on the same engine.

~~~text
tile_stack_eva02_sana_gemma270.py: 43 modules, 2023 lines
Relative error of output 0 in the simulator: 4.547e-03
Relative error of output 1 in the simulator: 4.138e-03
Relative error of output 2 in the simulator: 5.432e-03
1 passed
~~~

The fix was run again with one part left out at a time (lines of the changed kernel):
- src/sana/layer.py:7: needed; without it: E   AssertionError: relative error 8.878840e-01 > 2e-2 in output 1
- src/schedule.py:82: needed; without it: E   concourse.bass_interp.WorkerRaceCondition: Worker process crashed during simulation: 1 (exit code 1), 2 (exit code 1), 3 (exit code 1), 4 (exit code 1), 5 (exit code 1), 6 (exit code 1), 7 (exit c

## Why

The change fails in two places. In src/schedule.py line 82 the second issue(upto="s_up0") starts behind s_up0, so it never meets its stop name and issues everything through g_up. At that point queries has not set freed for s_q0, and Lane.wait skips None. The first run raised RaceCondition: SP's g_q1k write into slot 5 against PE's read in src/sana/qkv.py line 47. Stopping at s_down0 removed that error.

The first try's forecast of a pass left warm.keep(m, 3, 4) unchecked: its start=True matmuls overwrite the v0 bias opened in bank 3, and output 1 was off by 8.879e-01. With bank 5 the check passed; leaving out either edit failed.

In these runs, g_q1k's reuse of s_q0's slot held where queries was traced before g_q1k's issue, and raced where it was traced after.

Read before the verdict: src/schedule.py:15-94, src/common/stream.py:1-80, src/common/machine.py:1-80, src/sana/plan.py:1-70, src/gemma270/plan.py:10-75, src/sana/qkv.py:1-60, lib/concourse/race_detector.pyi:108-187, src/sana/mix.py:1-40.
